# Will this change to a Trainium2 kernel pass its check?

The kernel runs 3 model parts in a row (internlm, longf, tinymoe) on the 8 cores of one Trainium2 chip. It is written with Tile and Bass and kept as a source tree under src/, which a build step joins into one file. The check builds it, runs it in the instruction-level simulator with the race detector on, and compares the outputs with a reference. The source before the change passes.

## The change

~~~diff
--- a/src/common/order.py
+++ b/src/common/order.py
@@ -6,4 +6,7 @@
         engine.nop().then_inc(self.sems[n], 1)
     def hold(self, queue, n):
         queue.wait_ge(self.sems[n], 1)
+    def hold_sends(self, n):
+        with self.tc.tile_critical(name=f"hold_{n}", done={}):
+            self.hold(self.tc.nc.gpsimd, n)
 
--- a/src/common/softmax.py
+++ b/src/common/softmax.py
@@ -1,16 +1,15 @@
 from src.common.types import ALU, FN, FREE
 def exponents(nc, weights, scores, scale, small):
-    low, bias, total = (small[:, n, :] for n in range(3))
     for n, score in enumerate(scores):
-        nc.vector.reduce_max(low[:, n : n + 1], score, axis=FREE, negate=True)
-    nc.vector.tensor_single_scalar(bias, low, scale, ALU.mult)
-    for n, score in enumerate(scores):
-        one = slice(n, n + 1)
-        nc.scalar.activation(weights[n], score, FN.Exp, bias=bias[:, one], scale=scale, accum_out=total[:, one])
+        low, bias, total = (small[:, m, n : n + 1] for m in range(3))
+        nc.vector.reduce_max(low, score, axis=FREE, negate=True)
+        nc.vector.tensor_single_scalar(bias, low, scale, ALU.mult)
+        nc.scalar.activation(weights[n], score, FN.Exp, bias=bias, scale=scale, accum_out=total)
 def normalize(nc, weights, small):
-    nc.vector.reciprocal(small[:, 3, :], small[:, 2, :])
     for n, tile in enumerate(weights):
-        nc.vector.tensor_scalar_mul(tile, tile, small[:, 3, n : n + 1])
+        total, inverse = (small[:, m, n : n + 1] for m in (2, 3))
+        nc.vector.reciprocal(inverse, total)
+        nc.vector.tensor_scalar_mul(tile, tile, inverse)
 def softmax(nc, weights, scores, scale, small):
     exponents(nc, weights, scores, scale, small)
     normalize(nc, weights, small)
--- a/src/schedule.py
+++ b/src/schedule.py
@@ -102,7 +102,9 @@
             lambda: own.finish(k, self.link, p),
         )
         return {
+            "mark": lambda n: k.marks.pass_by(k.nc.tensor, n),
             "mark_sent": lambda n: k.marks.pass_by(k.nc.gpsimd, n),
+            "hold_sends": lambda n: k.marks.hold_sends(n),
             "late_consts": lambda: k.consts.late(),
             "warm": lambda n: keep_warm(k.nc, k.flips.take("warm", [P, 512], F32)[:], p.w_o[:, 0, 0:512], 2 * n),
             "near_consts": lambda: near.constants(k, p),
--- a/src/score.py
+++ b/src/score.py
@@ -38,7 +38,9 @@
 own_lift = step("own_lift")
 own_lower = step("own_lower")
 spread_norm = step("spread_norm")
+mark = step("mark")
 mark_sent = step("mark_sent")
+hold_sends = step("hold_sends")
 warm = step("warm")
 load_heads = step("load_heads")
 load_biases = step("load_biases")
@@ -66,23 +68,23 @@
     flip_weights(3), turn(4), mix(3), flip_heads(4), begin_weights(4), near_out(1), near_out(2), end_weights(4), near_out(3),
 )
 CROSSING = (
-    mark_sent(1), load_lift(0, 1, after=1), load_lower(0, after=1), links(0), near_consts(),
-    flip2(0), project2(0), flip2(1), flip_heads2(0), project2(1), flip2(2),
-    store_near(1, 2, 3), flip_heads2(1), project2(2), flip_weights(4), flip_heads2(2),
+    links(0), near_consts(), flip2(0), project2(0), flip2(1), flip_heads2(0), project2(1), flip2(2), mark(1),
+    load_lift(0, 1, after=1), store_near(1, 2, 3), flip_heads2(1), project2(2), flip_weights(4), flip_heads2(2),
 )
 LONGF = (
-    near_attend(0), mix(4), near_attend(1), near(0), near_attend(2), near_attend(3), mark_sent(2), load_lift(1, after=2),
-    flip_rows(), weigh2(0), far_out(1), far_out(2), near_out(4),
+    near_attend(0), mix(4), near_attend(1), near(0), warm(2), near_attend(2), near_attend(3),
+    flip_rows(), weigh2(0), mark(2), load_lift(1, after=2), load_lower(0, after=2), far_out(1), far_out(2), near_out(4),
     near(1), far_out(3), near(2), near_out(0), near(3), near(4), near(5), near(6),
     flip2(3), project2(3), load_small(),
     near(7), mark_sent(3), load_lower(1, after=3), load_lift(2), flip_heads2(3), far_out(4), far_out(0), load_own(),
     near(8), store_near(4), links(1),
 )
 TINYMOE = (
-    flip3(), flip_weights2(0), weigh2(1), mix2(0), lift(0, 0), scales(), flip_weights2(1), weigh2(2), lift(0, 1), mix2(1),
-    factors(), flip_weights2(2), weigh2(3), lift(0, 2), mix2(2), lift(0, 3), flip_weights2(3), mix2(3), own(0), gate(0),
-    load_lower(2), load_lift(3), lift(1), gate(1), load_lift(4), spread_norm(0), spread_norm(1), send_far(),
-    lower(0), load_lower(3), own(1), lift(2), own(2), gate(2), lower(1), load_lower(4), store_far(), expert(3), expert(4),
+    flip3(), flip_weights2(0), weigh2(1), mix2(0), lift(0, 0), lift(0, 1), scales(), flip_weights2(1), weigh2(2), lift(0, 2),
+    mix2(1), lift(0, 3), load_lift(3), factors(), flip_weights2(2), weigh2(3), lift(1, 0), mix2(2), lift(1, 1),
+    flip_weights2(3), mix2(3), own(0), load_lower(2), gate(0), lift(1, 2), lift(1, 3), load_lift(4), gate(1),
+    spread_norm(0), spread_norm(1), lower(0), load_lower(3), own(1), lift(2), own(2), gate(2), lower(1), load_lower(4),
+    expert(3), expert(4), mark(4), hold_sends(4), send_far(), store_far(),
     own_lift(0), own_lift(1), own_lift(2), own_lower(0), own_lower(1), own_lower(2), own_lower(3), own_lower(4),
     own_lower(5), own(3), lower(4), finish(0), own(4), finish(1), finish(2),
 )
~~~

## Review

The diff adds hold_sends and mark in src/common/order.py and src/schedule.py, and moves load_lift, load_lower and send_far. Which lines of src/ use marks, pass_by, hold, load_lift, load_lower, send_far and store_far?

~~~text
$ grep -rnE 'marks|pass_by|hold\(|hold_sends|load_lift|load_lower|send_far|store_far|tile_critical|Order|order import' src
src/tinymoe/pipeline.py:21:        with k.tc.tile_critical(name=f"expert_{x}", done=done):
src/score.py:22:send_far = step("send_far")
src/score.py:24:store_far = step("store_far")
src/score.py:56:load_lift = step("load_lift")
src/score.py:57:load_lower = step("load_lower")
src/score.py:59:    stats(0), flip(0), stats(1), fold(0), fold(1), load_w_o(), load_biases(), load_rows(), load_lift(0, 0),
src/score.py:69:    mark_sent(1), load_lift(0, 1, after=1), load_lower(0, after=1), links(0), near_consts(),
src/score.py:74:    near_attend(0), mix(4), near_attend(1), near(0), near_attend(2), near_attend(3), mark_sent(2), load_lift(1, after=2),
src/score.py:78:    near(7), mark_sent(3), load_lower(1, after=3), load_lift(2), flip_heads2(3), far_out(4), far_out(0), load_own(),
src/score.py:84:    load_lower(2), load_lift(3), lift(1), gate(1), load_lift(4), spread_norm(0), spread_norm(1), send_far(),
src/score.py:85:    lower(0), load_lower(3), own(1), lift(2), own(2), gate(2), lower(1), load_lower(4), store_far(), expert(3), expert(4),
src/schedule.py:66:            "send_far": lambda: output1.send_far(self.link, p),
src/schedule.py:68:            "store_far": lambda: output1.store_far(k, self.link, p),
src/schedule.py:105:            "mark_sent": lambda n: k.marks.pass_by(k.nc.gpsimd, n),
src/schedule.py:150:            "load_lift": lambda x, *which: self.load(loads3.lift_loads(k, p, x, which or (0, 1))),
src/schedule.py:151:            "load_lower": lambda x: self.load(loads3.lower_loads(k, p, x)),
src/internlm/output.py:25:def send_far(link, plan):
src/internlm/output.py:33:def store_far(k, link, plan):
src/common/stream.py:11:    def __init__(self, tc, marks, ring=16, soft=4):
src/common/stream.py:12:        self.tc, self.nc, self.marks, self.count = tc, tc.nc, marks, 0
src/common/stream.py:19:            with self.tc.tile_critical(name=f"load_{self.count}", done={(sem, 16): [load.tile] for sem, load in group}):
src/common/stream.py:21:                    self.marks.hold(getattr(self.nc, group[0][1].queue), mark)
src/common/order.py:4:    def pass_by(self, engine, n):
src/common/order.py:7:    def hold(self, queue, n):
src/common/program.py:3:from src.common.order import Marks
src/common/program.py:11:        self.marks = Marks(tc)
src/common/program.py:12:        self.stream = Stream(tc, self.marks)
~~~

The grep showed that pass_by and hold live in src/common/order.py, that src/schedule.py lines 66, 68, 105, 150 and 151 build the steps, and that src/common/stream.py line 21 holds a load's queue on a mark. How does src/schedule.py send the load steps?

~~~text
$ cat -n src/schedule.py | sed -n '85,164p'
85	            lambda: near.lift(k, p),
86	            lambda: near.begin_lower(k, p),
87	            lambda: near.lower(k, self.link, p),
88	            lambda: near.sum_parts(k, self.link, p),
89	            lambda: near.finish(k, p),
90	        )
91	        near_attention = (
92	            lambda: attention2.score_heads(k, p, group),
93	            lambda: attention2.soften(k, p, group),
94	            lambda: attention2.flip_weights(k, p, group),
95	            lambda: (attention2.mix_values(k, p, group, p.near_mix[:]), attention2.gather_near(self.link, p)),
96	        )
97	        own_steps = (
98	            lambda: attention2.scatter_own(self.link, p),
99	            lambda: own.project(k, p),
100	            lambda: own.gather_mid(k, self.link, p),
101	            lambda: own.scatter_parts(self.link, p),
102	            lambda: own.finish(k, self.link, p),
103	        )
104	        return {
105	            "mark_sent": lambda n: k.marks.pass_by(k.nc.gpsimd, n),
106	            "late_consts": lambda: k.consts.late(),
107	            "warm": lambda n: keep_warm(k.nc, k.flips.take("warm", [P, 512], F32)[:], p.w_o[:, 0, 0:512], 2 * n),
108	            "near_consts": lambda: near.constants(k, p),
109	            "flip_rows": lambda: params2.flip_rows(k, p),
110	            "spread_norm": lambda n: own.spread_norm(k, p, n),
111	            "flip2": lambda j: tokens2.flip_tokens(k, p, self.one, j),
112	            "project2": lambda j: qkv2.project(k, p, j),
113	            "flip_heads2": lambda j: qkv2.flip_heads(k, p, j),
114	            "links": lambda n: (near_links, last_links)[n](),
115	            "load_heads": lambda: self.load(loads2.head_loads(k, p, self.pool_core)),
116	            "load_biases": lambda: self.load(loads2.bias_loads(k, p, self.core)),
117	            "load_rows": lambda: self.load(loads2.row_loads(k, p)),
118	            "load_own": lambda: loads2.load_own_rows(k, p, self.one),
119	            "weigh2": lambda j: attention2.weigh(k, p, tile(j)),
120	            "flip_weights2": lambda j: attention2.flip_weights(k, p, tile(j)),
121	            "mix2": lambda j: attention2.mix_values(k, p, tile(j), p.mix[:, j * 128 : (j + 1) * 128]),
122	            "near_attend": lambda n: near_attention[n](),
123	            "near": lambda n: near_steps[n](),
124	            "own": lambda n: own_steps[n](),
125	            "own_lift": lambda f: own.lift(k, p, f),
126	            "own_lower": lambda s: own.lower(k, p, s),
127	        }
128	    def tinymoe(self):
129	        k, p = self.k, self.three
130	        sums, hidden = {}, {}
131	        def lift(x, *quarters):
132	            for quarter in quarters or range(4):
133	                experts3.lift(k, p, x, quarter, sums.setdefault(x, []))
134	        def gate(x):
135	            hidden[x] = experts3.gate(k, p, x, sums[x])
136	        pipeline = Pipeline(k.tc)
137	        def step(x):
138	            hidden[x] = pipeline.step(k, p, x, hidden[x - 1], self.sums)
139	        def lower(x):
140	            if x == 0:
141	                self.sums = experts3.output_banks(k)
142	            experts3.lower(k, p, x, hidden[x], self.sums)
143	        last_steps = (
144	            lambda: (output3.partial(k, p, self.sums), output3.scatter(self.link, p)),
145	            lambda: output3.finish(k, self.link, p),
146	            lambda: self.link.collect([self.two.landed, p.landed], lambda: (own.store_output(k, self.two), output3.store(k, p))),
147	        )
148	        return {
149	            "load_small": lambda: self.load(loads3.small_loads(k, p)),
150	            "load_lift": lambda x, *which: self.load(loads3.lift_loads(k, p, x, which or (0, 1))),
151	            "load_lower": lambda x: self.load(loads3.lower_loads(k, p, x)),
152	            "flip3": lambda: tokens3.flip_tokens(k, p, self.two),
153	            "scales": lambda: tokens3.scales(k, p),
154	            "factors": lambda: tokens3.factors(k, p),
155	            "lift": lift,
156	            "gate": gate,
157	            "lower": lower,
158	            "expert": step,
159	            "finish": lambda n: last_steps[n](),
160	        }
161	def run(tc, ins, outs, stack):
162	    with tc.manual_schedule():
163	        s = Schedule(Program(tc, ins, outs, stack))
164	        s.begin()
~~~

Lines 131 to 142 showed that lift(x, quarter) appends sums which gate(x) consumes; the diff now runs lift(1, 0) ahead of gate(0). Tile placement and how after reaches the stream were not in those lines. Which memory do experts3.lift, gate and output_banks take in src/tinymoe/experts.py?

~~~text
$ cat -n src/tinymoe/experts.py | sed -n '1,60p'
1	from src.common.pe import chain
2	from src.common.types import ALU, F32, FN, P
3	from src.tinymoe.config import BANK_COLUMNS, EXPERTS, HIDDEN_STEPS, SOURCE_WIDTH, STEPS, TOKENS, WIDTH
4	def lift_banks(k, count=2):
5	    return [k.lifts.take("lift", [P, HIDDEN_STEPS, TOKENS], F32) for _ in range(count)]
6	def lift_matrix(k, plan, w, bank, steps):
7	    for f in steps:
8	        last = chain(k.nc, bank[:, f, :], [(w[:, s, f * P : (f + 1) * P], plan.hT[:, s, :]) for s in range(STEPS)])
9	    return last
10	def lift(k, plan, x, quarter, sums):
11	    which, half = divmod(quarter, 2)
12	    if half == 0:
13	        sums += lift_banks(k, 1)
14	    lift_matrix(k, plan, (plan.gate, plan.up)[which][x], sums[which], (2 * half, 2 * half + 1))
15	def gate(k, plan, x, sums):
16	    nc = k.nc
17	    gated, lifted, hidden = plan.gated.take(), plan.lifted.take(), plan.hidden.take()
18	    wide = [P, HIDDEN_STEPS, TOKENS]
19	    nc.vector.tensor_tensor(gated[:], sums[0][:], plan.root[:].unsqueeze(1).to_broadcast(wide), ALU.mult)
20	    nc.scalar.activation(gated[:], gated[:], FN.Silu)
21	    nc.vector.tensor_tensor(lifted[:], sums[1][:], plan.factor[:, x, :].unsqueeze(1).to_broadcast(wide), ALU.mult)
22	    nc.vector.tensor_tensor(hidden[:], gated[:], lifted[:], ALU.mult)
23	    return hidden
24	def lower(k, plan, x, hidden, sums):
25	    for c, bank in enumerate(sums):
26	        for f in range(HIDDEN_STEPS):
27	            columns = plan.down[x][:, f, c * BANK_COLUMNS : (c + 1) * BANK_COLUMNS]
28	            first, last = (x, f) == (0, 0), (x, f) == (EXPERTS - 1, HIDDEN_STEPS - 1)
29	            end = k.nc.tensor.matmul(bank[:], lhsT=hidden[:, f, :], rhs=columns, start=first, stop=last, skip_group_check=True)
30	        if x == 0:
31	            residual(k, plan, c, bank)
32	    return end
33	def residual(k, plan, c, bank):
34	    for at in range(0, BANK_COLUMNS, 2 * P):
35	        s = (c * BANK_COLUMNS + at) // (2 * P) % (SOURCE_WIDTH // (2 * P))
36	        for b in range(2):
37	            out = bank[:, at + b : at + 2 * P : 2]
38	            k.nc.tensor.matmul(out, lhsT=plan.yT[:, 2 * s + b, :], rhs=k.consts.eighth[:], start=False, stop=False, skip_group_check=True)
39	def output_banks(k):
40	    return [k.arena.psum("down3", [TOKENS, BANK_COLUMNS], F32, bank) for bank in (1, 6, 7)][: WIDTH // BANK_COLUMNS]
~~~

Lines 10 to 23 showed that each half-zero lift takes one bank from k.lifts and that gate(x) reads both banks of x with plan.root and plan.factor; the number of slots was not there, while lines 39 and 40 put down3 on banks 1, 6 and 7. Where does src/ create k.lifts and place PSUM?

~~~text
$ grep -rnE 'lifts|psum\(|flips|banks?\b.*=|Ring\(|Rotat|\.take\(' src
src/tinymoe/tokens.py:9:        bank, mine = k.flips.take("flip", [P, SOURCE_STEPS // 2, TOKENS], BF16), range(b, SOURCE_STEPS, 2)
src/tinymoe/tokens.py:19:    total = k.sums.take("squares", [TOKENS, 1], F32)
src/tinymoe/tokens.py:30:    root = k.sums.take("root", [P, TOKENS], F32)
src/tinymoe/tokens.py:33:    factor = k.sums.take("factor", [P, EXPERTS, TOKENS], F32)
src/tinymoe/experts.py:4:def lift_banks(k, count=2):
src/tinymoe/experts.py:5:    return [k.lifts.take("lift", [P, HIDDEN_STEPS, TOKENS], F32) for _ in range(count)]
src/tinymoe/experts.py:17:    gated, lifted, hidden = plan.gated.take(), plan.lifted.take(), plan.hidden.take()
src/tinymoe/experts.py:29:            end = k.nc.tensor.matmul(bank[:], lhsT=hidden[:, f, :], rhs=columns, start=first, stop=last, skip_group_check=True)
src/tinymoe/experts.py:40:    return [k.arena.psum("down3", [TOKENS, BANK_COLUMNS], F32, bank) for bank in (1, 6, 7)][: WIDTH // BANK_COLUMNS]
src/tinymoe/plan.py:24:        self.hT = s.take("hT", [P, STEPS, TOKENS], BF16, "moe-moe2")
src/tinymoe/plan.py:25:        self.root = s.take("root3", [P, TOKENS], F32, "moe-moe2")
src/tinymoe/plan.py:26:        self.factor = s.take("factor", [P, EXPERTS, TOKENS], F32, "moe-moe2")
src/tinymoe/plan.py:29:        self.scale = d.take("scale3", [TOKENS, 1], F32, "moe")
src/tinymoe/plan.py:30:        self.high = d.take("high", [TOKENS, 1], BF16, "moe")
src/tinymoe/plan.py:31:        self.low = d.take("low", [TOKENS, 1], F32, "moe")
src/tinymoe/plan.py:32:        self.scales = d.take("scales", [TOKENS, 2, TOKENS], BF16, "moe")
src/tinymoe/plan.py:33:        self.yT = d.take("yT", [P, source, TOKENS], BF16, "moe")
src/tinymoe/plan.py:34:        self.squares = d.take("squares", [P, source, TOKENS], BF16, "moe")
src/tinymoe/plan.py:36:        self.gain = s.take("gain3", [P, STEPS // 2, 2], BF16, "attn2-moe2")
src/tinymoe/plan.py:37:        self.gates = s.take("gates", [TOKENS, EXPERTS], BF16, "attn2-moe2")
src/tinymoe/plan.py:39:        self.parts = s.take("parts3", [TOKENS, CORES, COLUMNS], BF16, "ffn2-out")
src/tinymoe/plan.py:40:        self.y_all = s.take("y3_all", [TOKENS, CORES, COLUMNS], BF16, "ffn2-out")
src/tinymoe/plan.py:41:        self.total = s.take("total3", [TOKENS, COLUMNS], BF16, "ffn2-out")
src/tinymoe/pipeline.py:12:        banks, gated, lifted, hidden = lift_banks(k), plan.gated.take(), plan.lifted.take(), plan.hidden.take()
src/schedule.py:107:            "warm": lambda n: keep_warm(k.nc, k.flips.take("warm", [P, 512], F32)[:], p.w_o[:, 0, 0:512], 2 * n),
src/internlm/tokens.py:22:    mean_square(k.nc, plan.mean_square[:, one], plan.x[i][:], WIDTH, plan.junk.take()[:])
src/internlm/tokens.py:27:    xT = plan.flipped[i] = plan.xT.take()
src/internlm/tokens.py:30:        bank = k.flips.take("flip", [P, HALF, P], BF16)
src/internlm/output.py:7:    out = k.outputs.take("proj", [P, x.shape[-1]], F32)
src/internlm/output.py:19:    y = plan.y.take()
src/internlm/plan.py:16:        self.xT = Ring(a, "xT", [P, STEPS, P], BF16, D, 2, "attn1")
src/internlm/plan.py:19:        self.w_near = s.take("w_near", [P, CORES, QUERIES, NEAR_COLUMNS], BF16, "load-proj1")
src/internlm/plan.py:20:        self.w_far = s.take("w_far", [P, CORES, QUERIES, FAR_COLUMNS], BF16, "load-proj1")
src/internlm/plan.py:21:        self.y = Ring(a, "y", [P, NEAR_COLUMNS], BF16, B + 24_576, 3, "proj1-attn2")
src/internlm/plan.py:23:        self.x_near = s.take("x_near", [P, TILES, NEAR_COLUMNS], BF16, "load-proj1")
src/internlm/plan.py:24:        self.x_far = s.take("x_far", [P, TILES, FAR_COLUMNS], BF16, "load-proj1")
src/internlm/plan.py:29:        self.junk = Ring(a, "junk", [P, WIDTH], BF16, A + 24_576, 1, "load")
src/internlm/plan.py:32:        self.gain = s.take("gain", [P, STEPS], BF16, "load-attn1")
src/internlm/plan.py:34:            [s.take(name, [P, len(part), HEAD // 2], BF16, "load-attn1") for name in ("cos", "sin")] for part in ANGLE_PARTS
src/internlm/plan.py:36:        self.root = s.take("root", [P, TILES], F32, "load-attn1")
(131 lines in all)
~~~

The first 40 of 131 lines showed some takers of k.lifts, k.flips and k.sums but not where these pools are built. src/common/program.py was named by the import of Marks at its line 3. How many slots and which banks do lifts, sums and flips have there?

~~~text
$ cat -n src/common/program.py | sed -n '1,50p'
1	from src.common.arena import END, SMALL, Area, Arena, Banks
2	from src.common.consts import Consts
3	from src.common.order import Marks
4	from src.common.stream import Stream
5	CONSTANTS_END = SMALL + 1088
6	class Program:
7	    def __init__(self, tc, ins, outs, stack):
8	        self.tc, self.nc, self.ins, self.outs = tc, tc.nc, ins, outs
9	        self.arena = Arena(tc, stack)
10	        self.consts = Consts(self.nc, Area(self.arena, SMALL, CONSTANTS_END))
11	        self.marks = Marks(tc)
12	        self.stream = Stream(tc, self.marks)
13	        self.flips = Banks(self.arena, [0, 1])
14	        self.pairs = Banks(self.arena, [2, 3])
15	        self.wide = Banks(self.arena, [2, 3, 4, 5], width=2)
16	        self.turns = Banks(self.arena, [5, 4])
17	        self.mixes = Banks(self.arena, [5])
18	        self.heads = Banks(self.arena, [6, 7])
19	        self.outputs = Banks(self.arena, [7, 6])
20	        self.near = Banks(self.arena, [2, 3], width=2)
21	        self.scores = Banks(self.arena, [4, 5, 0, 1, 4, 5, 4, 5, 4, 5])
22	        self.sums = Banks(self.arena, [6, 7])
23	        self.lifts = Banks(self.arena, [2, 3, 2, 3, 4, 5, 2, 3, 4, 5])
24	        self.lone = Banks(self.arena, [0])
25	        self.own = Banks(self.arena, [4, 5, 0])
26	    def area(self, start=CONSTANTS_END, end=END):
27	        return Area(self.arena, start, end)
~~~

Line 23 showed lifts over banks 2, 3, 2, 3, 4, 5, 2, 3, 4, 5, so the fifth and later quarters may meet: lift(1, 0) takes the third entry, bank 2, while gate(0) still has to read the first entry, also bank 2. src/common/program.py line 1 names src/common/arena.py. How does Banks.take hand out the same bank again, by freeing the older tile, waiting for it or sharing bytes?

~~~text
$ cat -n src/common/arena.py | sed -n '1,70p'
1	from math import prod
2	from src.common.types import BYTES
3	SLOT = 36_864
4	A, B, C, D = (n * SLOT for n in range(4))
5	SMALL = 4 * SLOT
6	END = 212_800
7	BANK = 2048
8	PHASES = ("load", "attn1", "proj1", "attn2", "crit2", "ffn2", "moe", "moe2", "out")
9	def size_of(shape, dtype):
10	    return -(-prod(shape[1:]) * BYTES[dtype] // 32) * 32
11	class Arena:
12	    def __init__(self, tc, stack):
13	        self.pool = stack.enter_context(tc.sbuf_pool(name="arena", bufs=1))
14	        self.banks = stack.enter_context(tc.psum_pool(name="banks", bufs=1))
15	        self.spots = []
16	        self.count = 0
17	    def fresh(self, name):
18	        self.count += 1
19	        return f"{name}_{self.count}"
20	    def claim(self, name, at, size, life):
21	        first, last = (PHASES.index(x) for x in (life.split("-") * 2)[:2])
22	        assert at % 32 == 0 and at + size <= END, (name, at, size)
23	        for other, lo, hi, since, until in self.spots:
24	            clash = at < hi and lo < at + size and first <= until and since <= last
25	            assert not clash, f"{name} and {other} share bytes"
26	        self.spots.append((name, at, at + size, first, last))
27	    def put(self, name, shape, dtype, at):
28	        label = self.fresh(name)
29	        return self.pool.tile(list(shape), dtype, name=label, tag=label, offset=at)
30	    def sbuf(self, name, shape, dtype, at, life):
31	        self.claim(name, at, size_of(shape, dtype), life)
32	        return self.put(name, shape, dtype, at)
33	    def psum(self, name, shape, dtype, bank):
34	        assert bank + -(-prod(shape[1:]) * BYTES[dtype] // BANK) <= 8, name
35	        label = self.fresh(name)
36	        return self.banks.tile(list(shape), dtype, name=label, tag=label, offset=bank * BANK)
37	class Area:
38	    def __init__(self, arena, start, end):
39	        self.arena, self.at, self.end = arena, start, end
40	    def _room(self, name, shape, dtype, count=1):
41	        at = self.at
42	        self.at += size_of(shape, dtype) * count
43	        assert self.at <= self.end, f"{name} ends at {self.at}, past {self.end}"
44	        return at
45	    def take(self, name, shape, dtype, life):
46	        return self.arena.sbuf(name, shape, dtype, self._room(name, shape, dtype), life)
47	    def ring(self, name, shape, dtype, count, life):
48	        return Ring(self.arena, name, shape, dtype, self._room(name, shape, dtype, count), count, life)
49	class Banks:
50	    def __init__(self, arena, banks, width=1):
51	        self.arena, self.places, self.turn = arena, banks[::width], 0
52	    def take(self, name, shape, dtype):
53	        bank = self.places[self.turn % len(self.places)]
54	        self.turn += 1
55	        return self.arena.psum(name, shape, dtype, bank)
56	class Ring:
57	    def __init__(self, arena, name, shape, dtype, at, count, life):
58	        self.arena, self.name, self.shape, self.dtype, self.at, self.count, self.turn = arena, name, list(shape), dtype, at, count, 0
59	        self.size = size_of(shape, dtype)
60	        arena.claim(name, at, self.size * count, life)
61	    def take(self):
62	        at = self.at + self.size * (self.turn % self.count)
63	        self.turn += 1
64	        return self.arena.put(self.name, self.shape, self.dtype, at)
~~~

Lines 33 to 55 showed that Banks.take neither frees nor waits; it makes a fresh tile with a new tag at offset bank * BANK, so lift(1, 0) and the first tile of lift(0, 0) share bank 2 before gate(0). Which lines of lib/concourse handle a pool tile given an explicit offset over an older tile?

~~~text
$ grep -rnE 'offset=offset|overlap|released|deadlock|stale|use.after|manual_schedule|tile_release' lib/concourse/tile.py
(library or docs, not printed)
~~~

The matches in lib/concourse/tile.py did not show the rule for overlapping offsets, so that question stays open. Do the pages under docs/ state what a tile placed at an explicit offset does to an older tile?

~~~text
$ grep -rnE 'offset=|overlap|same bytes|older tile|earlier tile|evict|releas|another tensor|manual_schedule' docs
(library or docs, not printed)
~~~

The search pointed to docs/trainium-docs/programming-models/02-tile.md lines 29 to 55, where line 48 starts the rule for overlapping offsets: overlap is allowed and the first write of a tile waits. Do lines 44 to 84 say which users it waits for?

~~~text
$ cat -n docs/trainium-docs/programming-models/02-tile.md | sed -n '44,84p'
(library or docs, not printed)
~~~

Line 48 showed that the first write of a tile on shared bytes waits for the last use of the older tile, so the first matmul of lift(1, 0) on bank 2 waits for the vector read of gate(0); line 62 names one deadlock. Which engine calls do mix2 and flip_weights2 issue between lift(1, 0) and gate(0)?

~~~text
$ grep -rnE 'def (mix_values|flip_weights|weigh|soften|chain|scatter_own|copy|turn|flip)|nc\.(vector|scalar|any|tensor|gpsimd)\.|as attention2|attention2 *=|attention as' src/hymba
grep: src/hymba: No such file or directory
~~~

That folder does not exist in src/, so the lines of mix2 and flip_weights2 stayed unshown. src/schedule.py lines 119 to 121 call attention2.mix_values, flip_weights and weigh. Where is attention2 imported from, and where do functions of those names sit?

~~~text
$ grep -rnE 'as attention2|attention as|import.*attention|def (mix_values|flip_weights|weigh|chain|scatter_own)|nc\.(vector|scalar|any)\.[a-z_]*copy|mixes\.take|turns\.take|def copy' src
src/tinymoe/tokens.py:23:    nc.vector.tensor_copy(plan.high[:], plan.scale[:])
src/tinymoe/tokens.py:32:    nc.vector.tensor_copy(plan.root[:], root[:])
src/tinymoe/tokens.py:36:    nc.vector.tensor_copy(plan.factor[:], factor[:])
src/schedule.py:7:from src.internlm import attention as attention1
src/schedule.py:15:from src.longf import attention as attention2
src/internlm/tokens.py:15:        k.nc.vector.tensor_copy(plan.gain_wide[:], plan.gain[:])
src/internlm/attention.py:24:def weigh(k, plan, i):
src/internlm/attention.py:27:def flip_weights(k, plan, i):
src/internlm/attention.py:32:        bank = turns.take("turn", [P, count, P], BF16)
src/internlm/attention.py:36:def mix_values(k, link, plan, i):
src/common/evac.py:2:def copy(nc, engine, out, src):
src/common/evac.py:4:        nc.scalar.copy(out, src)
src/common/evac.py:6:        nc.vector.tensor_copy(out, src)
src/common/pe.py:3:def chain(nc, out, pairs, start=True, stop=True):
src/common/norms.py:27:    nc.vector.tensor_copy(other[0:64, :], mine[64:128, :])
src/common/norms.py:28:    nc.vector.tensor_copy(other[64:128, :], mine[0:64, :])
src/longf/params.py:13:    k.nc.vector.tensor_copy(plan.params[:, : BLOCKS - 1, 0:ROWS], bank[:, : BLOCKS - 1, 0:ROWS])
src/longf/params.py:14:    k.nc.vector.tensor_copy(plan.params[:, BLOCKS - 1, 0:HIDDEN_STEPS], bank[:, BLOCKS - 1, 0:HIDDEN_STEPS])
src/longf/attention.py:38:def weigh(k, plan, group):
src/longf/attention.py:41:def flip_weights(k, plan, group):
src/longf/attention.py:50:def mix_values(k, plan, group, out):
src/longf/attention.py:60:def scatter_own(link, plan):
~~~

The grep showed that attention2 is src/longf/attention.py (src/schedule.py line 15), with weigh at 38, flip_weights at 41, mix_values at 50 and scatter_own at 60. For mix2(2), flip_weights2(3) and mix2(3), which sit between lift(1, 0) and gate(0), which engine evacuates each bank?

~~~text
$ cat -n src/longf/attention.py | sed -n '14,72p'
14	def tile_group(j):
15	    return Group(slice(j * P, (j + 1) * P), P, range(max(0, j - 1), min(TILES, j + 2)))
16	def masks(k, plan, group):
17	    if group.count == NEAR:
18	        return [(0, plan.near_mask)]
19	    own = group.queries.start // P
20	    return [(n * P, k.consts.since if key < own else k.consts.upto) for n, key in enumerate(group.keys) if key != own]
21	def score(k, plan, group, h):
22	    width = len(group.keys) * P
23	    out = k.scores.take("score2", [group.count, width], F32)
24	    mine = slice(h * HEAD, (h + 1) * HEAD)
25	    keys = plan.qkT[mine, 1, group.keys[0] * P : (group.keys[-1] + 1) * P]
26	    k.nc.tensor.matmul(out[:], lhsT=plan.qkT[mine, 0, group.queries], rhs=keys, start=True, stop=False)
27	    adds = masks(k, plan, group)
28	    for last, (at, mask) in enumerate(adds, 1):
29	        pair = (k.consts.ident[: group.count, : group.count], mask[:])
30	        chain(k.nc, out[:, at : at + mask.shape[-1]], [pair], start=False, stop=last == len(adds))
31	    return out
32	def score_heads(k, plan, group):
33	    plan.scored[group] = [score(k, plan, group, h)[:] for h in range(HEADS)]
34	def soften(k, plan, group):
35	    tiles = plan.weighted[group] = [plan.weights.take() for _ in range(HEADS)]
36	    flat = [t[: group.count].rearrange("t j r -> t (j r)")[:, : len(group.keys) * P] for t in tiles]
37	    softmax(k.nc, flat, plan.scored[group], SCALE, plan.small.take()[: group.count])
38	def weigh(k, plan, group):
39	    score_heads(k, plan, group)
40	    soften(k, plan, group)
41	def flip_weights(k, plan, group):
42	    turned = []
43	    for h, engine in enumerate(("dve", "act")):
44	        bank = k.flips.take("flip", [P, len(group.keys), group.count], BF16)
45	        weights = plan.weighted[group][h]
46	        flip(k.nc, bank, [weights[: group.count, n, :] for n in range(len(group.keys))], k.consts.ident)
47	        turned.append(plan.weightsT.take())
48	        copy(k.nc, engine, turned[h][:, : len(group.keys), : group.count], bank[:])
49	    plan.weighted[group] = turned
50	def mix_values(k, plan, group, out):
51	    sums = k.sums.take("mix2", [P, group.count], F32)
52	    for h in range(HEADS):
53	        at = 2 * HEADS * HEAD + h * HEAD
54	        turned = plan.weighted[group][h]
55	        pairs = [(plan.qkv[:, key, at : at + HEAD], turned[:, n, : group.count]) for n, key in enumerate(group.keys)]
56	        chain(k.nc, sums[h * HEAD : (h + 1) * HEAD, :], pairs)
57	    copy(k.nc, "act", out, sums[:])
58	def gather_near(link, plan):
59	    link.gather(plan.near_mix_all[:], plan.near_mix[:], "R e t -> S e R t")
60	def scatter_own(link, plan):
61	    link.scatter(plan.mix_all[:], plan.mix[:], "R e (S t) -> S e R t")
~~~

The lines showed that mix_values evacuates on act, but flip_weights copies head 0 on dve at lines 43 to 48 of src/longf/attention.py. In the new order flip_weights2(3) stands after lift(1, 0) and ahead of gate(0), which likely closes a cycle between tensor and vector. The marks, the load buffers and the moved send_far were not opened and stay open. Does the run of the changed kernel stop on that cycle?

## Verdict

1. The change runs lift(1, 0) and lift(1, 1) before gate(0); before, lift(1) followed gate(0).
2. src/common/program.py line 23 gives lifts the banks 2, 3, 2, 3, 4, 5 and so on. src/tinymoe/experts.py lines 12 and 13 take one bank at quarters 0 and 2. Expert 0 gets banks 2 and 3, and lift(1, 0) gets bank 2 again. The list of takes was cut at 40 lines, so another taker of k.lifts is not excluded.
3. gate(0) reads sums[0], in bank 2, on vector (experts.py line 19). src/common/arena.py lines 33 to 55 make a fresh tile at the same offset, and Tile makes its first write wait for the last use of the older tile. So the tensor matmul of lift(1, 0) waits for gate(0).
4. Between them stands flip_weights2(3). Its flip, likely on tensor, queues behind lift(1, 0), and its head 0 copy goes to dve (src/longf/attention.py lines 43 to 48), ahead of gate(0) on vector.
5. The copy waits for the flip, the flip stands behind lift(1, 0), lift(1, 0) waits for gate(0), and gate(0) stands behind the copy. The cycle is likely refused by the build. The old order had gate(0) ahead of lift(1).
6. Open, not read to the end: increments of mark(4) against hold_sends(4), the load_lower and load_lift buffers, the later send_far, and the per-column softmax. They weigh less than the cycle.

Forecast: deadlock.

## The check

~~~text
tile_stack_internlm_longf_tinymoe.py: 39 modules, 1423 lines
E   concourse.bass_interp.DeadlockException: Deadlock detected!
E   Tile lift_291_2186 (needed by I-2187, InstMatmult from src/common/pe.py:6) is waiting for a slot of tag 'lift_291' (without tag= or offset=, a tile's tag is its name) of pool 'banks' (bufs=1); live tiles on the bytes of that tag's free slots: lift_267_1974.
E   If tiles on the same bytes must be live at the same time, give one of them other bytes, for example with offset= or a larger ring window.
Core 0 deadlocked waiting for tile slot lift_291_2186 (space=PSUM, bytes=262144, tag=Some("lift_291_banks_100")) in I-2187
(cores stuck: [0]; every core's waits and its program are in check.log)
1 failed
~~~

## Finding the cause

The build stopped as the lines led one to expect: lift_291, a new bank tile, waits for a slot of bytes still held by lift_267. Moving expert 1 to banks 4 and 5 would cure that only if their other users end in time. Which lines of src/ take k.own, k.near, k.wide, k.turns, k.mixes, k.pairs, k.lone, k.scores or k.lifts?

~~~text
$ grep -rnE '\.(own|near|wide|turns|mixes|pairs|lone|scores|lifts|heads)\.take|k\.(own|near|wide|turns|mixes|pairs|lone|scores|lifts)\b|lift_banks' src
src/tinymoe/experts.py:4:def lift_banks(k, count=2):
src/tinymoe/experts.py:5:    return [k.lifts.take("lift", [P, HIDDEN_STEPS, TOKENS], F32) for _ in range(count)]
src/tinymoe/experts.py:13:        sums += lift_banks(k, 1)
src/tinymoe/pipeline.py:3:from src.tinymoe.experts import lift_banks, lift_matrix, lower
src/tinymoe/pipeline.py:12:        banks, gated, lifted, hidden = lift_banks(k), plan.gated.take(), plan.lifted.take(), plan.hidden.take()
src/internlm/attention.py:8:    ring = k.pairs if i < BANK_TILES else k.wide
src/internlm/attention.py:30:    turns = k.pairs if count == TILES else k.turns
src/internlm/attention.py:37:    out = (k.sums if i == TILES - 1 else k.mixes).take("mix", [HEAD, QUERIES, P], F32)
src/internlm/qkv.py:7:        plan.projected[i] = k.heads.take("qkv", [P, QKV], F32)
src/longf/near.py:23:    out = plan.near_out = k.near.take("near_out", BANKS, F32)
src/longf/near.py:49:    out = plan.near_down = k.near.take("near_down", BANKS, F32)
src/longf/own.py:10:    out = k.lone.take("out2", [P, HALF], F32)
src/longf/own.py:19:    bank = k.lone.take("flip", [P, BLOCKS, P], BF16)
src/longf/own.py:34:    bank = k.own.take("hidden2", [P, TOKENS], F32)
src/longf/own.py:38:    bank = k.own.take("down2", [P, TOKENS], F32)
src/longf/own.py:49:    bank = k.lone.take("rows", [P, BLOCKS, P], F32)
src/longf/attention.py:23:    out = k.scores.take("score2", [group.count, width], F32)
~~~

Which tiles and instructions besides lift_291 and lift_267 does the log name as waiting, and in which source files and lines do they stand?

~~~text
$ grep -rnE 'waiting|live tiles|lift_2|src/[a-z]+/[a-z]+\.py:[0-9]+' check.log
2:Core 0, ins I-2188, InstMatmult from src/common/pe.py:6 deadlocked waiting for instruction I-2187, InstMatmult from src/common/pe.py:6 to start in instruction I-2188
3:Core 0, ins I-2189, InstMatmult from src/common/pe.py:6 deadlocked waiting for instruction I-2188, InstMatmult from src/common/pe.py:6 to start in instruction I-2189
4:Core 0, ins I-2190, InstMatmult from src/common/pe.py:6 deadlocked waiting for instruction I-2189, InstMatmult from src/common/pe.py:6 to start in instruction I-2190
5:Core 0, ins I-2191, InstMatmult from src/common/pe.py:6 deadlocked waiting for instruction I-2190, InstMatmult from src/common/pe.py:6 to start in instruction I-2191
6:Core 0, ins I-2192, InstMatmult from src/common/pe.py:6 deadlocked waiting for instruction I-2191, InstMatmult from src/common/pe.py:6 to start in instruction I-2192
7:Core 0, ins I-2193, InstMatmult from src/common/pe.py:6 deadlocked waiting for instruction I-2192, InstMatmult from src/common/pe.py:6 to start in instruction I-2193
8:Core 0, ins I-2194, InstMatmult from src/common/pe.py:6 deadlocked waiting for instruction I-2193, InstMatmult from src/common/pe.py:6 to start in instruction I-2194
9:Core 0, ins I-2195, InstMatmult from src/common/pe.py:6 deadlocked waiting for instruction I-2194, InstMatmult from src/common/pe.py:6 to start in instruction I-2195
10:Core 0, ins I-2196, InstMatmult from src/common/pe.py:6 deadlocked waiting for instruction I-2195, InstMatmult from src/common/pe.py:6 to start in instruction I-2196
11:Core 0, ins I-2197, InstMatmult from src/common/pe.py:6 deadlocked waiting for instruction I-2196, InstMatmult from src/common/pe.py:6 to start in instruction I-2197
12:Core 0, ins I-2198, InstMatmult from src/common/pe.py:6 deadlocked waiting for instruction I-2197, InstMatmult from src/common/pe.py:6 to start in instruction I-2198
13:Core 0, ins I-2199, InstMatmult from src/common/pe.py:6 deadlocked waiting for instruction I-2198, InstMatmult from src/common/pe.py:6 to start in instruction I-2199
14:Core 0, ins I-2200, InstMatmult from src/common/pe.py:6 deadlocked waiting for instruction I-2198, InstMatmult from src/common/pe.py:6 to start in instruction I-2200
15:Core 0, ins I-2200, InstMatmult from src/common/pe.py:6 deadlocked waiting for instruction I-2199, InstMatmult from src/common/pe.py:6 to start in instruction I-2200
16:Core 0, ins I-2201, InstMatmult from src/common/pe.py:6 deadlocked waiting for instruction I-2198, InstMatmult from src/common/pe.py:6 to start in instruction I-2201
17:Core 0, ins I-2201, InstMatmult from src/common/pe.py:6 deadlocked waiting for instruction I-2200, InstMatmult from src/common/pe.py:6 to start in instruction I-2201
18:Core 0, ins I-2202, InstMatmult from src/common/pe.py:6 deadlocked waiting for instruction I-2198, InstMatmult from src/common/pe.py:6 to start in instruction I-2202
[cut]
~~~

The first grep showed takers of k.own in src/longf/own.py lines 34 and 38 and k.scores in src/longf/attention.py line 23, and the log showed matmuls queued one behind another after I-2187. When do own.lift, own.lower and own.project open banks 4, 5 and 0, and which engines read them?

~~~text
$ cat -n src/longf/own.py | sed -n '8,60p'
8	LAST = ("g_m", "b_m")
9	def project(k, plan):
10	    out = k.lone.take("out2", [P, HALF], F32)
11	    k.nc.tensor.matmul(out[:], lhsT=k.consts.ident[:], rhs=plan.x_own[:], start=True, stop=False, skip_group_check=True)
12	    pairs = [(k.consts.row(ROW_O, ROWS, OWN), plan.rows[:]), *((plan.mix_all[:, r, :], plan.w_o[:, r, :]) for r in range(WORKERS))]
13	    for n, (lhsT, w) in enumerate(pairs):
14	        for h in range(2):
15	            columns, last = w[:, h * HALF : (h + 1) * HALF], n == len(pairs) - 1
16	            k.nc.tensor.matmul(out[h * OWN : (h + 1) * OWN, :], lhsT=lhsT, rhs=columns, start=False, stop=last, skip_group_check=True)
17	    standardize_pairs(k.nc, plan.wide[:], out[:], EPS, plan.scratch.take(), k.consts.half[:])
18	def gather_mid(k, link, plan):
19	    bank = k.lone.take("flip", [P, BLOCKS, P], BF16)
20	    flip(k.nc, bank, cut(plan.wide[:]), k.consts.ident)
21	    for s in range(STEPS):
22	        h, b = divmod(s, BLOCKS)
23	        gain, bias = norm_of(plan, "a", s)
24	        scale_and_shift(k.nc, ("dve", "act")[h], plan.midT[:, s, :], bank[:, b, h * OWN : (h + 1) * OWN], gain, bias)
25	    link.gather(plan.midT_all[:], plan.midT[:], "R p s t -> S p R s t")
26	    k.nc.vector.tensor_single_scalar(plan.eighth[:], plan.params[:, 0:STEPS, ROW_DOWN], 1.0 / CORES, ALU.mult)
27	def spread_norm(k, plan, n):
28	    out = k.sums.take("spread", [P, HALF], F32)
29	    for h in range(2):
30	        row = k.consts.row(ROW_NORMS + NORMS.index(LAST[n]), ROWS, OWN)
31	        chain(k.nc, out[h * OWN : (h + 1) * OWN, :], [(row, plan.rows[:, h * HALF : (h + 1) * HALF])])
32	    copy(k.nc, "act", plan.norms[:, n, :], out[:])
33	def lift(k, plan, f):
34	    bank = k.own.take("hidden2", [P, TOKENS], F32)
35	    chain(k.nc, bank[:], [(plan.w_up[:, s, f * P : (f + 1) * P], plan.midT_all[:, :, s, :]) for s in range(STEPS)])
36	    k.nc.scalar.activation(plan.hidden[:, f, :], bank[:], FN.Gelu_apprx_tanh, bias=up_bias(plan, f))
37	def lower(k, plan, s):
38	    bank = k.own.take("down2", [P, TOKENS], F32)
39	    chain(k.nc, bank[:], [(plan.w_down[:, f, s * P : (s + 1) * P], plan.hidden[:, f, :]) for f in range(HIDDEN_STEPS)])
40	    sums, bias = bank[:].rearrange("p (r t) -> p r t", t=OWN), plan.eighth[:, s : s + 1]
41	    if s % 2:
42	        k.nc.scalar.activation(plan.part[:, :, s, :], sums, FN.Identity, bias=bias)
43	    else:
44	        k.nc.vector.tensor_scalar_add(plan.part[:, :, s, :], sums, bias)
45	def scatter_parts(link, plan):
46	    link.scatter(plan.parts[:], plan.part[:].rearrange("p r s t -> p r (s t)"), "R p S c -> S p R c")
47	def finish(k, link, plan):
48	    add_parts(k.nc, plan.total[:].rearrange("p s t -> p (s t)"), plan.parts[:])
49	    bank = k.lone.take("rows", [P, BLOCKS, P], F32)
50	    for s in range(STEPS):
51	        h, b = divmod(s, BLOCKS)
52	        pairs = [(t[:, s, :], k.consts.ident[:]) for t in (plan.midT, plan.total)]
53	        chain(k.nc, bank[h * OWN : (h + 1) * OWN, b, :], pairs)
54	    standardize_pairs(k.nc, plan.wide[:], bank[:].rearrange("p b c -> p (b c)"), EPS, plan.scratch.take(), k.consts.half[:])
55	    for out, op, n in ((plan.wide, ALU.mult, 0), (plan.y, ALU.add, 1)):
56	        k.nc.vector.tensor_tensor(out[:], plan.wide[:], plan.norms[:, n, :], op)
57	    plan.landed = link.to_first([plan.midT_all[:]], [(lambda rank: plan.midT_all[:, rank], plan.y[:].rearrange("p (s t) -> p s t", s=STEPS))])
58	def store_output(k, plan):
59	    rows = k.outs[1][:, :].rearrange("(r t) (h c) -> h t r c", t=OWN, h=2)
60	    for h in range(2):
~~~

Lines 9 to 46 showed that k.own is opened by own_lift and own_lower and project uses k.lone, and scalar and vector read the banks; own_lift stands after expert(4) in the new TINYMOE. The patch must leave no second stop: where does Marks in src/common/order.py make its semaphores?

~~~text
$ cat -n src/common/order.py | sed -n '1,14p'
1	class Marks:
2	    def __init__(self, tc):
3	        self.tc, self.sems = tc, {}
4	    def pass_by(self, engine, n):
5	        self.sems[n] = self.tc.alloc_semaphore(f"mark_{n}")
6	        engine.nop().then_inc(self.sems[n], 1)
7	    def hold(self, queue, n):
8	        queue.wait_ge(self.sems[n], 1)
9	    def hold_sends(self, n):
10	        with self.tc.tile_critical(name=f"hold_{n}", done={}):
11	            self.hold(self.tc.nc.gpsimd, n)
~~~

Marks holds a dictionary and allocates its semaphore at pass_by, so mark(4) exists before hold_sends(4) waits on it. The diff also moves load_lift(3) to after lift(0, 3) and load_lift(4) to after lift(1, 3). On which buffers do src/tinymoe loads of gate, up and down go, and where are the gated, lifted and hidden rings?

~~~text
$ grep -rnE 'def (lift_loads|lower_loads|small_loads)|Load\(|Ring|ring\(|\.ring|plan\.(gate|up|down)\b|self\.(gate|up|down|gated|lifted|hidden)\b' src/tinymoe
src/tinymoe/experts.py:14:    lift_matrix(k, plan, (plan.gate, plan.up)[which][x], sums[which], (2 * half, 2 * half + 1))
src/tinymoe/experts.py:27:            columns = plan.down[x][:, f, c * BANK_COLUMNS : (c + 1) * BANK_COLUMNS]
src/tinymoe/plan.py:16:        self.gate, self.up, self.down = [], [], []
src/tinymoe/plan.py:18:            self.gate.append(a.sbuf("gate", [P, STEPS, HIDDEN], BF16, lift, lift_life))
src/tinymoe/plan.py:19:            self.up.append(a.sbuf("up", [P, STEPS, HIDDEN], BF16, lift + MATRIX, lift_life))
src/tinymoe/plan.py:20:            self.down.append(a.sbuf("down", [P, HIDDEN_STEPS, WIDTH], BF16, lower, lower_life))
src/tinymoe/plan.py:22:        self.gated = s.ring("gated", [P, HIDDEN_STEPS, TOKENS], F32, 2, "moe-moe2")
src/tinymoe/plan.py:23:        self.lifted = s.ring("lifted", [P, HIDDEN_STEPS, TOKENS], F32, 2, "moe-moe2")
src/tinymoe/plan.py:35:        self.hidden = k.area(D, D + 1536).ring("hidden3", [P, HIDDEN_STEPS, TOKENS], BF16, 2, "moe-moe2")
src/tinymoe/loads.py:4:def small_loads(k, plan):
src/tinymoe/loads.py:5:    yield Load(plan.gates, plan.gates[:], k.ins["tinymoe_gates"][:, :])
src/tinymoe/loads.py:6:    yield Load(plan.gain, plan.gain[:], k.ins["tinymoe_g_m"][:].rearrange("(s p b) -> p s b", p=P, b=2), "gpsimd")
src/tinymoe/loads.py:11:        yield Load(tile, out[:, rows, :], src[:, rows, :])
src/tinymoe/loads.py:12:def lift_loads(k, plan, x, which):
src/tinymoe/loads.py:13:    for name, tile in [(("gate", plan.gate[x]), ("up", plan.up[x]))[n] for n in which]:
src/tinymoe/loads.py:16:def lower_loads(k, plan, x):
src/tinymoe/loads.py:17:    tile = plan.down[x]
src/tinymoe/pipeline.py:7:        self.lifted, self.scaled, self.opened, self.closed, self.lowered = (
src/tinymoe/pipeline.py:13:        matrices = (plan.gate[x], plan.up[x])
src/tinymoe/pipeline.py:15:            (self.lifted, 2): list(matrices),
src/tinymoe/pipeline.py:19:            (self.lowered, 1): [plan.down[x - 1], before, *sums, plan.hT],
src/tinymoe/pipeline.py:23:                lift_matrix(k, plan, w, bank, range(HIDDEN_STEPS)).then_inc(self.lifted, 1)
src/tinymoe/pipeline.py:29:        nc.vector.wait_ge(self.lifted, 1)
src/tinymoe/pipeline.py:33:        nc.vector.wait_ge(self.lifted, 2)
~~~

The bank order for experts 3 and 4 depends on src/tinymoe/pipeline.py, where line 12 takes both banks at once and line 21 opens a critical section, as earlier greps showed. In what order does step(x) issue matmuls, gate and lower?

~~~text
$ cat -n src/tinymoe/pipeline.py | sed -n '1,50p'
1	from src.common.types import ALU, FN, P
2	from src.tinymoe.config import HIDDEN_STEPS, TOKENS
3	from src.tinymoe.experts import lift_banks, lift_matrix, lower
4	WIDE = [P, HIDDEN_STEPS, TOKENS]
5	class Pipeline:
6	    def __init__(self, tc):
7	        self.lifted, self.scaled, self.opened, self.closed, self.lowered = (
8	            tc.alloc_semaphore(f"expert_{name}") for name in ("lifted", "scaled", "opened", "closed", "lowered")
9	        )
10	    def step(self, k, plan, x, before, sums):
11	        nc = k.nc
12	        banks, gated, lifted, hidden = lift_banks(k), plan.gated.take(), plan.lifted.take(), plan.hidden.take()
13	        matrices = (plan.gate[x], plan.up[x])
14	        done = {
15	            (self.lifted, 2): list(matrices),
16	            (self.scaled, 2): [*banks, plan.root, plan.factor],
17	            (self.opened, 1): [],
18	            (self.closed, 1): [gated, lifted, hidden],
19	            (self.lowered, 1): [plan.down[x - 1], before, *sums, plan.hT],
20	        }
21	        with k.tc.tile_critical(name=f"expert_{x}", done=done):
22	            for w, bank in zip(matrices, banks):
23	                lift_matrix(k, plan, w, bank, range(HIDDEN_STEPS)).then_inc(self.lifted, 1)
24	            lower(k, plan, x - 1, before, sums).then_inc(self.lowered, 1)
25	            self._open(nc, plan, x, banks, gated, lifted, hidden)
26	        return hidden
27	    def _open(self, nc, plan, x, banks, gated, lifted, hidden):
28	        root, factor = (t.unsqueeze(1).to_broadcast(WIDE) for t in (plan.root[:], plan.factor[:, x, :]))
29	        nc.vector.wait_ge(self.lifted, 1)
30	        nc.vector.tensor_tensor(gated[:], banks[0][:], root, ALU.mult).then_inc(self.scaled, 1)
31	        nc.scalar.wait_ge(self.scaled, 1)
32	        nc.scalar.activation(gated[:], gated[:], FN.Silu).then_inc(self.opened, 1)
33	        nc.vector.wait_ge(self.lifted, 2)
34	        nc.vector.tensor_tensor(lifted[:], banks[1][:], factor, ALU.mult).then_inc(self.scaled, 1)
35	        nc.vector.wait_ge(self.scaled, 2)
36	        nc.vector.wait_ge(self.opened, 1)
37	        nc.vector.tensor_tensor(hidden[:], gated[:], lifted[:], ALU.mult).then_inc(self.closed, 1)
~~~

The plan file has gate, up and down built at src/tinymoe/plan.py lines 16 to 20, with rings of 2 for gated, lifted and hidden, and step(x) issues both lift matrices and then lower(x - 1). For load_lift(3), load_lift(4) and load_lower(2), which experts share bytes?

~~~text
$ cat -n src/tinymoe/plan.py | sed -n '8,42p'
8	    (B, "load-moe", B + 2 * MATRIX, "crit2-moe"),
9	    (C + MATRIX, "ffn2-moe", C, "moe"),
10	    (A, "moe2", A + 2 * MATRIX, "moe2"),
11	    (B, "moe2", B + 2 * MATRIX, "moe2"),
12	)
13	class Plan:
14	    def __init__(self, k):
15	        a = k.arena
16	        self.gate, self.up, self.down = [], [], []
17	        for lift, lift_life, lower, lower_life in PLACES:
18	            self.gate.append(a.sbuf("gate", [P, STEPS, HIDDEN], BF16, lift, lift_life))
19	            self.up.append(a.sbuf("up", [P, STEPS, HIDDEN], BF16, lift + MATRIX, lift_life))
20	            self.down.append(a.sbuf("down", [P, HIDDEN_STEPS, WIDTH], BF16, lower, lower_life))
21	        s = k.area(WORK + 2048, WORK_END - 1760)
22	        self.gated = s.ring("gated", [P, HIDDEN_STEPS, TOKENS], F32, 2, "moe-moe2")
23	        self.lifted = s.ring("lifted", [P, HIDDEN_STEPS, TOKENS], F32, 2, "moe-moe2")
24	        self.hT = s.take("hT", [P, STEPS, TOKENS], BF16, "moe-moe2")
25	        self.root = s.take("root3", [P, TOKENS], F32, "moe-moe2")
26	        self.factor = s.take("factor", [P, EXPERTS, TOKENS], F32, "moe-moe2")
27	        source = SOURCE_WIDTH // P
28	        d = k.area(D + 3520, GATHERED)
29	        self.scale = d.take("scale3", [TOKENS, 1], F32, "moe")
30	        self.high = d.take("high", [TOKENS, 1], BF16, "moe")
31	        self.low = d.take("low", [TOKENS, 1], F32, "moe")
32	        self.scales = d.take("scales", [TOKENS, 2, TOKENS], BF16, "moe")
33	        self.yT = d.take("yT", [P, source, TOKENS], BF16, "moe")
34	        self.squares = d.take("squares", [P, source, TOKENS], BF16, "moe")
35	        self.hidden = k.area(D, D + 1536).ring("hidden3", [P, HIDDEN_STEPS, TOKENS], BF16, 2, "moe-moe2")
36	        self.gain = s.take("gain3", [P, STEPS // 2, 2], BF16, "attn2-moe2")
37	        self.gates = s.take("gates", [TOKENS, EXPERTS], BF16, "attn2-moe2")
38	        s = k.area(GATHERED, GATHERED + 10_240)
39	        self.parts = s.take("parts3", [TOKENS, CORES, COLUMNS], BF16, "ffn2-out")
40	        self.y_all = s.take("y3_all", [TOKENS, CORES, COLUMNS], BF16, "ffn2-out")
41	        self.total = s.take("total3", [TOKENS, COLUMNS], BF16, "ffn2-out")
42	        self.part = a.sbuf("part3", [TOKENS, WIDTH], BF16, C, "moe2-out")
~~~

The first grep of src/tinymoe placed small_loads, lift_loads and lower_loads at lines 4, 12 and 16 of src/tinymoe/loads.py. On which queues do these loads go, and can one of them block gate(0)?

~~~text
$ cat -n src/tinymoe/loads.py | sed -n '1,24p'
1	from src.common.stream import Load
2	from src.common.types import P
3	PIECES = 2
4	def small_loads(k, plan):
5	    yield Load(plan.gates, plan.gates[:], k.ins["tinymoe_gates"][:, :])
6	    yield Load(plan.gain, plan.gain[:], k.ins["tinymoe_g_m"][:].rearrange("(s p b) -> p s b", p=P, b=2), "gpsimd")
7	def pieces(tile, out, src):
8	    size = out.shape[1] // PIECES
9	    for c in range(PIECES):
10	        rows = slice(c * size, (c + 1) * size)
11	        yield Load(tile, out[:, rows, :], src[:, rows, :])
12	def lift_loads(k, plan, x, which):
13	    for name, tile in [(("gate", plan.gate[x]), ("up", plan.up[x]))[n] for n in which]:
14	        src = k.ins[f"tinymoe_w_{name}"][x, :, :].rearrange("(s p b) n -> p s (b n)", p=P, b=2)
15	        yield from pieces(tile, tile[:].rearrange("p (s b) n -> p s (b n)", b=2), src)
16	def lower_loads(k, plan, x):
17	    tile = plan.down[x]
18	    yield from pieces(tile, tile[:], k.ins["tinymoe_w_down"][x, :, :].rearrange("(s p) n -> p s n", p=P))
~~~

Lines 10 and 11 of src/tinymoe/plan.py put the expert 3 matrices on A and the expert 4 matrices on B, and src/tinymoe/loads.py names gpsimd for the gain load; line 7, with expert 0, was not shown. No load queue was seen to block gate(0). Does an alternation of banks 2, 3 and 4, 5 in src/common/program.py line 23 remove the stop and leave the outputs right?

The message names the first matmul of lift_291, which waits for bytes still held by lift_267. src/common/program.py line 23 gives experts 0 and 1 the same banks 2 and 3, which suited an order with gate(0) ahead of lift(1). The changed TINYMOE in src/score.py puts lift(1, 0) first and gate(0) after flip_weights2(3). The matmul waits for the vector read of bank 2 in gate(0). That read stands on vector behind the dve copy of flip_weights2(3), and the copy needs a flip that stands on tensor behind the matmul. The cure gives expert 1 banks 4 and 5, whose older score2 tiles are read by the softmax of weigh2(3), ahead of lift(1, 0); later experts alternate, each after the gate that read its banks.

~~~diff
--- a/src/common/program.py
+++ b/src/common/program.py
@@ -20,7 +20,7 @@
         self.near = Banks(self.arena, [2, 3], width=2)
         self.scores = Banks(self.arena, [4, 5, 0, 1, 4, 5, 4, 5, 4, 5])
         self.sums = Banks(self.arena, [6, 7])
-        self.lifts = Banks(self.arena, [2, 3, 2, 3, 4, 5, 2, 3, 4, 5])
+        self.lifts = Banks(self.arena, [2, 3, 4, 5])
         self.lone = Banks(self.arena, [0])
         self.own = Banks(self.arena, [4, 5, 0])
     def area(self, start=CONSTANTS_END, end=END):
~~~

The build likely gets past lift_291 and the check likely passes. Expert 2 reuses banks 2 and 3 after gate(0), expert 3 banks 4 and 5 after gate(1), expert 4 banks 2 and 3 after gate(2). The remaining doubt is the moved send_far and the new marks, which were not traced to the end.

~~~text
tile_stack_internlm_longf_tinymoe.py: 39 modules, 1423 lines
Relative error of output 0 in the simulator: 3.731e-03
Relative error of output 1 in the simulator: 7.041e-03
Relative error of output 2 in the simulator: 8.213e-03
1 passed
~~~

## Why

The changed TINYMOE in src/score.py puts lift(1, 0) ahead of gate(0), while src/common/program.py line 23 gave experts 0 and 1 the same PSUM banks, 2 and 3. The build stopped with lift_291 waiting for bytes on which lift_267 was live, likely the first tiles of experts 1 and 0. By the source, gate(0) reads bank 2 on vector behind the dve copy of flip_weights2(3), whose flip follows lift(1, 0); this likely closes the cycle, but the message does not name that copy. With lifts on banks 2, 3, 4, 5 the check passed. That patch also moved experts 2 to 4, so the run does not isolate expert 1.

In these runs, lifting expert 1 before gate(0) failed on expert 0's banks and held on banks 4 and 5, while the source before the change shared banks but had gate(0) first.

Read before the verdict: src/schedule.py:85-164, src/tinymoe/experts.py:1-60, src/common/program.py:1-50, src/common/arena.py:1-70, docs/trainium-docs/programming-models/02-tile.md:44-84, src/longf/attention.py:14-72.
